# Will this change to a Trainium2 kernel pass its check?

The kernel runs 3 model parts in a row (fnetl, yuan, dsdec) on the 8 cores of one Trainium2 chip. It is written with Tile and Bass and kept as a source tree under src/, which a build step joins into one file. The check builds it, runs it in the instruction-level simulator with the race detector on, and compares the outputs with a reference. The source before the change passes.

## The change

~~~diff
--- a/src/common/constants.py
+++ b/src/common/constants.py
@@ -1,19 +1,19 @@
 import numpy as np
 from concourse import mybir
+from src.common.layout import vector
 from src.common.stream import Load
 COPY = mybir.ActivationFunctionType.Copy
 IDENT, TURN_Y, TURN_D, CAUSAL, BLOCKS = 0, 128, 256, 384, 512
 MASKED = -float(2**100)
 VECTORS = {}
 _COLUMNS = (
-    ("fnetl_g_a0", 8), ("fnetl_b_a0", 8), ("fnetl_b_m0up", 4), ("fnetl_b_m0down", 8), ("fnetl_g_b0", 8), ("fnetl_b_b0", 8),
-    ("yuan_g_a", 16), ("yuan_g_m", 16), ("dsdec_g_a", 16), ("dsdec_g_c", 4), ("dsdec_g_m", 16), ("dsdec_cos", 1), ("dsdec_sin", 1),
+    ("fnetl_g_a0", 8, 8), ("fnetl_b_a0", 8, 8), ("fnetl_b_m0up", 4, 4), ("fnetl_b_m0down", 8, 8), ("fnetl_g_b0", 8, 8), ("fnetl_b_b0", 8, 8),
+    ("yuan_g_a", 16, 8), ("yuan_g_m", 16, 8), ("dsdec_g_a", 16, 8), ("dsdec_g_m", 16, 8),
 )
 _at = 0
-for _name, _blocks in _COLUMNS:
-    VECTORS[_name] = (_at, _blocks)
+for _name, _blocks, _span in _COLUMNS:
+    VECTORS[_name] = (_at, _blocks, _span)
     _at += _blocks
-ROWS = _at
 def tables():
     t = np.zeros((128, 640), np.float32)
     t[:, :128] = np.eye(128)
@@ -26,22 +26,15 @@
         t[32 * b : 32 * b + 32, BLOCKS + b] = 1.0
     return t
 def vec(kit, name, first=0, count=None):
-    at, blocks = VECTORS[name]
-    return kit.arena["VEC"][:, at + first : at + first + (blocks if count is None else count)]
+    at, blocks, _ = VECTORS[name]
+    return kit.arena["VECB"][:, at + first : at + first + (blocks if count is None else count)]
+def vector_loads(kit, layer):
+    return [vector(kit, name, at, span) for name, (at, _, span) in VECTORS.items() if name.startswith(layer)]
 def start_tables(kit, engine):
-    a, ins, rows = kit.arena, kit.ins, kit.arena["VECR"]
+    a = kit.arena
     table = kit.nc.inline_tensor(tables(), name="tables")
     kit.stream.start(Load("IDF", a["IDF"], a["IDF"][:], table[:, 0:128]))
-    loads = [Load("TABF", a["TABF"], a["TABF"][:], table[:, 128:640])]
-    for name, (at, blocks) in VECTORS.items():
-        src = ins[name]
-        if name in ("dsdec_cos", "dsdec_sin"):
-            src = src[:, :].unsqueeze(1).to_broadcast([1, 4, 32])
-            dst = rows[at : at + 1, :].rearrange("a (r w) -> a r w", r=4)
-        else:
-            src, dst = src[:].rearrange("(r w) -> r w", w=128), rows[at : at + blocks, :]
-        loads.append(Load(name, rows, dst, src))
-    kit.stream.aside(engine, loads)
+    kit.stream.aside(engine, [Load("TABF", a["TABF"], a["TABF"][:], table[:, 128:640]), *vector_loads(kit, "fnetl")])
 def cast_tables(kit):
     nc, dve, a, hold = kit.nc, kit.dve, kit.arena, kit.stream.hold
     hold(nc.vector, "IDF")
@@ -49,12 +42,7 @@
     nc.vector.memset(a["ONES_B"][:], 1.0)
     nc.vector.memset(a["EPS"][:], 1e-6)
     return identity
-def turn_vectors(kit, bank):
-    nc, pe, dve, a = kit.nc, kit.pe, kit.dve, kit.arena
-    kit.stream.hold(nc.vector, "TABF")
-    nc.vector.tensor_copy(a["CB"][:, 128:640], a["TABF"][:])
-    kit.stream.hold(nc.tensor, "TABF")
-    turned = a.bank(bank, ROWS, dtype=mybir.dt.bfloat16)
-    pe.hold(nc.vector, pe.tick(nc.tensor.transpose(turned, a["VECR"][:ROWS, :], a["CB"][:ROWS, :ROWS])))
-    return dve.tick(nc.vector.tensor_copy(a["VEC"][:, :ROWS], turned))
+def cast_rest(kit):
+    kit.stream.hold(kit.nc.vector, "TABF")
+    kit.dve.tick(kit.nc.vector.tensor_copy(kit.arena["CB"][:, 128:640], kit.arena["TABF"][:]))
 
--- /dev/null
+++ b/src/common/layout.py
@@ -0,0 +1,16 @@
+from src.common.stream import Load
+def cols(block, span=8, size=1024):
+    first = size * (block // span)
+    return slice(first + block % span, first + size, span)
+def load(kit, place, name, pieces=1, *, span=8, key=None):
+    a, src, out = kit.arena[place], kit.ins[name], []
+    for first in range(0, src.shape[0], 128 * span):
+        whole = src[first : first + 128 * span, :].rearrange("(p k) f -> p k f", k=span)
+        at, step = first // 128, span // pieces
+        out += [Load(key or place, a, a[:, at + i : at + i + step, :], whole[:, i : i + step, :]) for i in range(0, span, step)]
+    return out
+def vector(kit, name, at, span=8):
+    src, vecb = kit.ins[name], kit.arena["VECB"]
+    blocks = src.shape[0] // 128
+    return Load(name, vecb, vecb[:, at : at + blocks].rearrange("p (h k) -> p h k", k=span), src[:].rearrange("(h p k) -> p h k", p=128, k=span))
+
--- a/src/common/plan.py
+++ b/src/common/plan.py
@@ -14,7 +14,8 @@
     "CB": ("K", 0, (128, 640), bf),
     "ONES_B": ("K", 1280, (128, 128), bf),
     "IDF": ("K", 1536, (128, 128), f32),
-    "VEC": ("K", 2048, (128, 114), f32),
+    "VECB": ("K", 2048, (128, 108), bf),
+    "TURN3": ("K", 2272, (128, 2), bf),
     "EPS": ("K", 2528, (128, 1), f32),
     "COS2": ("K", 2560, (128, 320), bf),
     "SIN2": ("K", 3200, (128, 320), bf),
@@ -29,7 +30,6 @@
     "PT": ("C", 4160, (128, 8, 2, 80), bf),
     "XO": ("C", 6720, (128, 1024), bf),
     "TABF": ("C", 8768, (128, 512), f32),
-    "VECR": ("C", 11328, (128, 128), bf),
     "CSN": ("C", 11584, (128, 2, 3, 128), bf),
     "Y0R": ("C", 13120, (128, 1024), bf),
     "WU1": ("D", 0, (128, 8, 512), bf),
@@ -46,8 +46,7 @@
     "X1B1": ("E", 27520, (128, 4, 80), bf),
     "X1R": ("E", 28160, (128, 8, 80), f32),
     "H1": ("E", 30720, (128, 4, 640), bf),
-    "FOLD": ("H", 0, (128, 4, 256), f32),
-    "BAB": ("E", 21760, (128, 8), bf),
+    "FOLD": ("H", 0, (128, 4, 256), bf),
     "Y0T": ("E", 35840, (128, 8, 80), bf),
     "WG": ("A", 0, (128, 16, 688), bf),
     "WU": ("A", 22016, (128, 16, 688), bf),
--- a/src/dsdec/loads.py
+++ b/src/dsdec/loads.py
@@ -1,6 +1,6 @@
+from src.common import constants, layout
 from src.common.stream import Load
-from src.dsdec.config import HID, KC, KD, MINE, TILES
-from src.yuan.loads import halves
+from src.dsdec.config import HID, KC, MINE, TILES
 def cache(kit):
     a, ins, out = kit.arena, kit.ins, []
     for b in range(MINE):
@@ -8,12 +8,22 @@
         out += [Load("LAT", a["LAT"], a["LAT"][:, b, t : t + 4], whole[:, t : t + 4]) for t in (0, 4)]
     rot = ins["dsdec_rot_past"][:, :, :].rearrange("b (p t) c -> p b t c", t=TILES)
     return out + [Load("ROT", a["ROT"], a["ROT"][:], rot)]
+def angles(kit):
+    t, out = kit.arena["TURN3"], []
+    for c, name in enumerate(("dsdec_cos", "dsdec_sin")):
+        out += [Load("TURN3", t, t[32 * h : 32 * h + 32, c : c + 1], kit.ins[name][:, :].rearrange("o e -> e o")) for h in range(2)]
+    return out
+def latent(kit, place, name):
+    return Load(place, kit.arena[place], kit.arena[place][:], kit.ins[name][:, :, :].rearrange("(p k) h e -> p k (h e)", k=KC))
 def plan(kit):
-    a, ins, out = kit.arena, kit.ins, cache(kit)
-    for place, name in (("WUK", "dsdec_w_uk"), ("WUV", "dsdec_w_uv")):
-        out.append(Load(place, a[place], a[place][:], ins[name][:, :, :].rearrange("(k p) h e -> p k (h e)", k=KC)))
-    out += halves(kit, "WQ3", "dsdec_w_q", KD) + halves(kit, "WKV", "dsdec_w_kv", KD, 1) + halves(kit, "WO3", "dsdec_w_o", 2)
-    out += halves(kit, "WG3", "dsdec_w_gate", KD, 4) + halves(kit, "WU3", "dsdec_w_up", KD, 4)
+    a, ins, out = kit.arena, kit.ins, constants.vector_loads(kit, "dsdec") + angles(kit) + cache(kit)
+    out += [latent(kit, "WUK", "dsdec_w_uk"), latent(kit, "WUV", "dsdec_w_uv")]
+    out += layout.load(kit, "WQ3", "dsdec_w_q") + layout.load(kit, "WKV", "dsdec_w_kv")
+    src = ins["dsdec_w_o"]
+    out += [Load("WO3", a["WO3"], a["WO3"][:, h, :], src[128 * h : 128 * h + 128, :]) for h in range(2)]
+    gate, up = layout.load(kit, "WG3", "dsdec_w_gate", 2), layout.load(kit, "WU3", "dsdec_w_up", 2)
+    for pair in zip(gate, up):
+        out += pair
     wd, src = a["WD3"], ins["dsdec_w_down"]
     out += [Load("WD3", wd, wd[:, k, :], src[128 * k : 128 * k + 128, :]) for k in range(5)]
     return out + [Load("WD3", wd, wd[: HID - 640, 5, :], src[640:HID, :])]
--- a/src/dsdec/new_token.py
+++ b/src/dsdec/new_token.py
@@ -1,4 +1,5 @@
 from concourse import mybir
+from src.common.layout import cols
 from src.dsdec.config import DOWN, KC, LATENT, MINE
 ACTF, ALU, BF = mybir.ActivationFunctionType, mybir.AluOpType, mybir.dt.bfloat16
 def run(kit, rows_bank, turned_bank, key_bank):
@@ -18,7 +19,7 @@
     dve.hold(nc.tensor, dve.tick(nc.vector.scalar_tensor_tensor(lat, rows[:, :LATENT], rate, a["GCR"][:, :], ALU.mult, ALU.mult)))
     turned = a.bank(turned_bank, 4 * KC, dtype=BF)
     for k in range(KC):
-        nc.tensor.transpose(turned[:, 4 * k : 4 * k + 3], a["LNB"][:MINE, 128 * k : 128 * k + 128], ident[:MINE, :MINE])
+        nc.tensor.transpose(turned[:, 4 * k : 4 * k + 3], a["LNB"][:MINE, cols(k, KC, LATENT)], ident[:MINE, :MINE])
     key = a.bank(key_bank, MINE, rows=64)
     ins = nc.tensor.matmul(key, a["M3S"][:DOWN, :], a["GQ"][:DOWN, 7, 30:33], start=True, stop=True)
     pe.hold(nc.vector, pe.tick(ins))
--- a/src/dsdec/stage_attend.py
+++ b/src/dsdec/stage_attend.py
@@ -1,5 +1,6 @@
 from concourse import mybir
 from src.common.constants import BLOCKS
+from src.common.layout import cols
 from src.dsdec import new_token
 from src.dsdec.config import KC, MINE, SCALE, TILES
 ACTF, ALU, AX, BF = mybir.ActivationFunctionType, mybir.AluOpType, mybir.AxisListType, mybir.dt.bfloat16
@@ -95,7 +96,7 @@
         act.hold(nc.tensor, mixed)
         turned = a.bank(7, KC * ROWS, dtype=BF)
         for k in range(KC):
-            ins = nc.tensor.transpose(turned[:, ROWS * k : ROWS * k + ROWS], a["CTX"][:ROWS, 128 * k : 128 * k + 128], a["CB"][:ROWS, :ROWS])
+            ins = nc.tensor.transpose(turned[:, ROWS * k : ROWS * k + ROWS], a["CTX"][:ROWS, cols(k, KC, 128 * KC)], a["CB"][:ROWS, :ROWS])
         pe.hold(nc.vector, pe.tick(ins))
         out = a["CS"][:].rearrange("p s (k h) -> p s k h", h=2)
         src = turned.rearrange("p (k r) -> p k r", r=32)[:, :, 0:16].rearrange("p k (s h) -> p s k h", h=2)
--- a/src/dsdec/stage_cache.py
+++ b/src/dsdec/stage_cache.py
@@ -1,5 +1,6 @@
 from concourse import mybir
-from src.common.constants import IDENT, TURN_D, vec
+from src.common.constants import IDENT, TURN_D
+from src.common.layout import cols
 from src.dsdec.config import KC, TILES
 ALU, BF = mybir.AluOpType, mybir.dt.bfloat16
 def turn_tiles(kit, banks, jobs):
@@ -22,21 +23,21 @@
     with kit.section("dsdec_prepare") as s:
         nc.vector.memset(a["QP"][:], 0.0)
         nc.vector.memset(a["QS"][:], 0.0)
-        turn = nc.vector.tensor_scalar_mul(a["M3"][:64, 64:128], a["CB"][:64, TURN_D : TURN_D + 64], vec(kit, "dsdec_sin")[:64])
+        turn = nc.vector.tensor_scalar_mul(a["M3"][:64, 64:128], a["CB"][:64, TURN_D : TURN_D + 64], a["TURN3"][:64, 1:2])
         dve.tick(turn)
         dve.chain()
-        m3, cos = a["M3"][:64, 0:64], vec(kit, "dsdec_cos")[:64]
+        m3, cos = a["M3"][:64, 0:64], a["TURN3"][:64, 0:1]
         dve.tick(nc.vector.scalar_tensor_tensor(m3, a["CB"][:64, IDENT : IDENT + 64], cos, a["M3"][:64, 64:128], ALU.mult, ALU.add))
         jobs = [(a["WUKT"][:, h, :], [a["WUK"][:, k, 128 * h : 128 * h + 128] for k in range(KC)], 128) for h in range(2)]
         turn_tiles(kit, (0, 1, 2, 3), jobs + sequence_jobs(kit, 0))
         s.ends(pe, *a.get("WUK", "LAT", "ROT", "CB"))
         s.ends(act, *a.get("WUKT", "LATT", "ROTT"))
-        s.ends(dve, *a.get("WUKT", "LATT", "ROTT", "QP", "QS", "M3", "VEC"))
+        s.ends(dve, *a.get("WUKT", "LATT", "ROTT", "QP", "QS", "M3", "TURN3"))
         s.ends_all(pe, act, dve)
 def sequence_jobs(kit, b):
     a, jobs = kit.arena, []
     for k in range(KC):
-        tiles = [a["LAT"][:, b, t, 128 * k : 128 * k + 128] for t in range(TILES)]
+        tiles = [a["LAT"][:, b, t, cols(k, KC, 128 * KC)] for t in range(TILES)]
         jobs.append((a["LATT"][:, k, b, :], tiles, 128))
     return jobs + [(a["ROTT"][:64, b, :], [a["ROT"][:, b, t, :] for t in range(TILES)], 64)]
 def turn_sequence(kit, b):
--- a/src/dsdec/stage_ffn.py
+++ b/src/dsdec/stage_ffn.py
@@ -1,4 +1,5 @@
 from concourse import mybir
+from src.common.layout import cols
 from src.dsdec import small_norm
 from src.dsdec.config import B, FT, KD, LAST
 ACTF, MULT = mybir.ActivationFunctionType, mybir.AluOpType.mult
@@ -35,12 +36,12 @@
         for m in range(KD):
             for k, (first, count) in enumerate(FT):
                 ins = nc.tensor.matmul(
-                    out[:, m, :], a["WD3"][:count, k, 128 * m : 128 * m + 128], a["HID3"][:count, k, :], start=k == 0, stop=k == len(FT) - 1
+                    out[:, m, :], a["WD3"][:count, k, cols(m)], a["HID3"][:count, k, :], start=k == 0, stop=k == len(FT) - 1
                 )
         pe.hold(nc.scalar, pe.tick(ins))
         act.tick(nc.scalar.copy(a["FS"][:], out))
         s.ends(pe, *a.get("GX", "GO", "CB", "SQ3", "ONES_B", "H3T", "WG3", "WU3", "HID3", "WD3"))
         s.ends(act, *a.get("SQ3", "LNR", "EPS", "SG3", "FS"))
-        s.ends(dve, *a.get("X4", "HT3", "H3T", "LNR", "VEC", "SG3", "HID3"))
+        s.ends(dve, *a.get("X4", "HT3", "H3T", "LNR", "VECB", "SG3", "HID3"))
         s.ends_all(pe, act, dve)
 
--- a/src/dsdec/stage_finish.py
+++ b/src/dsdec/stage_finish.py
@@ -17,7 +17,8 @@
             line, engine = (dve, nc.vector) if half else (act, nc.scalar)
             copy = nc.vector.tensor_copy if half else nc.scalar.copy
             pe.hold(engine, pe.tick(ins))
-            line.tick(copy(a["Y2R"][:B, 1024 * half : 1024 * half + 1024], rows))
+            out = a["Y2R"][:B, 1024 * half : 1024 * half + 1024].rearrange("r (p m) -> r m p", m=8)
+            line.tick(copy(out, rows.rearrange("r (m p) -> r m p", m=8)))
         s.ends(pe, *a.get("GF", "CB", "Y2T"))
         s.ends(act, a["Y2R"])
         s.ends(dve, *a.get("X4", "Y2T", "Y2R"))
--- a/src/dsdec/stage_out.py
+++ b/src/dsdec/stage_out.py
@@ -1,3 +1,4 @@
+from src.common.layout import cols
 from src.dsdec.config import B, KC, KD
 def run(kit):
     nc, a, pe, act, dve = kit.nc, kit.arena, kit.pe, kit.act, kit.dve
@@ -15,7 +16,7 @@
         for m in range(KD):
             for head in range(2):
                 ins = nc.tensor.matmul(
-                    out[:, m, :], a["WO3"][:, head, 128 * m : 128 * m + 128], a["MX3"][:, head, :], start=head == 0, stop=head == 1
+                    out[:, m, :], a["WO3"][:, head, cols(m)], a["MX3"][:, head, :], start=head == 0, stop=head == 1
                 )
         pe.hold(nc.scalar, pe.tick(ins))
         act.tick(nc.scalar.copy(a["OS"][:], out))
--- a/src/dsdec/stage_queries.py
+++ b/src/dsdec/stage_queries.py
@@ -41,6 +41,6 @@
         act.tick(nc.scalar.copy(out, by_owner(turned)))
         s.ends(pe, *a.get("SQ3", "ONES_B", "H3T", "WQ3", "WKV", "WUKT", "QB", "M3"))
         s.ends(act, *a.get("GX", "SQ3", "LNR", "EPS", "QB", "QS"))
-        s.ends(dve, *a.get("GX", "HT3", "H3T", "LNR", "VEC", "QS"))
+        s.ends(dve, *a.get("GX", "HT3", "H3T", "LNR", "VECB", "QS"))
         s.ends_all(pe, act, dve)
 
--- a/src/fnetl/dft.py
+++ b/src/fnetl/dft.py
@@ -1,4 +1,5 @@
 from concourse import mybir
+from src.common.layout import cols
 from src.fnetl.config import KD, KT, ROWS
 BANK_OF = {m: (1 + m // 3, 160 * (m % 3)) for m in range(KD)}
 V_BANKS = (4, 5)
@@ -21,7 +22,7 @@
         for m in range(KD):
             bank, at = BANK_OF[m]
             ins = nc.tensor.matmul(
-                a.bank(bank, 160, at=at), a["X"][:, i, 128 * m : 128 * m + 128], ctt[:, i, :],
+                a.bank(bank, 160, at=at), a["X"][:, i, cols(m)], ctt[:, i, :],
                 start=i == 0 and m % 3 == 0, stop=i == KT - 1, skip_group_check=True,
             )
             if i == KT - 1 and (m % 3 == 2 or m == KD - 1):
@@ -44,18 +45,19 @@
         return a.bank(V_BANKS[m // 4], ROWS, at=ROWS * (m % 4))
     for m in range(KD):
         nc.tensor.matmul(
-            value(m), a["XO"][:80, 128 * m : 128 * m + 128], ident[:80, :80], start=m % 4 == 0, stop=False, skip_group_check=True
+            value(m), a["XO"][:80, cols(m)], ident[:80, :80], start=m % 4 == 0, stop=False, skip_group_check=True
         )
     for k in range(KD):
         if k % 3 == 0:
             line, count = ready[BANK_OF[k][0]]
             line.hold(nc.tensor, count)
         for c, place in enumerate(("CD", "SD")):
-            hold(nc.tensor, f"{place}{k}")
+            if k % 2 == 0:
+                hold(nc.tensor, f"{place}{k}")
             last = k == KD - 1 and c == 1
             for m in range(KD):
                 ins = nc.tensor.matmul(
-                    value(m), a[place][:, k, 128 * m : 128 * m + 128], pt[:, k, c, :], start=False, stop=last, skip_group_check=True
+                    value(m), a[place][:, k, cols(m)], pt[:, k, c, :], start=False, stop=last, skip_group_check=True
                 )
                 if last and m % 4 == 3:
                     pe.tick(ins)
--- a/src/fnetl/loads.py
+++ b/src/fnetl/loads.py
@@ -1,15 +1,14 @@
+from src.common import constants, layout
 from src.common.stream import Load
 from src.fnetl.config import KD, KF, KT
 def plan(kit):
     a, ins = kit.arena, kit.ins
     out = [Load(f"CT{c}", a["CT"], a["CT"][:80, c, :], ins[name][:, :]) for c, name in enumerate(("fnetl_cos_t", "fnetl_sin_t"))]
     out += [Load(f"X{i}", a["X"], a["X"][:, i, :], ins["fnetl_x"][128 * i : 128 * i + 128, :]) for i in range(KT)]
-    for k in range(KD):
+    for k in range(0, KD, 2):
         for place, name in (("CD", "fnetl_cos_d"), ("SD", "fnetl_sin_d")):
-            out.append(Load(f"{place}{k}", a[place], a[place][:, k, :], ins[name][128 * k : 128 * k + 128, :]))
-    for place, name, blocks in (("WU1", "fnetl_w_m0up", KD), ("WD1", "fnetl_w_m0down", KF)):
-        whole = ins[name][:, :].rearrange("(k p) f -> p k f", k=blocks)
-        for half in (slice(0, blocks // 2), slice(blocks // 2, blocks)):
-            out.append(Load(place, a[place], a[place][:, half, :], whole[:, half, :]))
-    return out
+            rows = ins[name][:, :].rearrange("(p k) f -> p k f", k=KD)
+            out.append(Load(f"{place}{k}", a[place], a[place][:, k : k + 2, :], rows[:, k : k + 2, :]))
+    out += layout.load(kit, "WU1", "fnetl_w_m0up", 2)
+    return out + layout.load(kit, "WD1", "fnetl_w_m0down", 2, span=KF)
 
--- a/src/fnetl/stage_ffn.py
+++ b/src/fnetl/stage_ffn.py
@@ -1,11 +1,14 @@
 from concourse import mybir
 from src.common import fold, norm
 from src.common.constants import vec
+from src.common.layout import cols
 from src.fnetl.config import KD, KF, ROWS
 from src.yuan.prepare import FoldHalves
 GELU, ALU = mybir.ActivationFunctionType.Gelu_apprx_tanh, mybir.AluOpType
 HALF = 4 * ROWS
 BIAS_BANK = 7
+def hidden(m):
+    return cols(m, KF, 128 * KF)
 def residual(kit):
     nc, a, dve, pool = kit.nc, kit.arena, kit.dve, kit.pool
     both = a["STAT"][:, 0:KD]
@@ -16,14 +19,10 @@
     pool.tick(nc.gpsimd.tensor_tensor(a["X1R"][:], a["X1R"][:], norm.along(both, ROWS), ALU.add))
 def hidden_bias(kit):
     nc, a, pe, dve = kit.nc, kit.arena, kit.pe, kit.dve
-    column, out = a["BAB"], a["STAT"][:, KD : KD + KF]
-    dve.hold(nc.tensor, dve.tick(nc.vector.tensor_copy(column[:], vec(kit, "fnetl_b_a0"))))
-    sums = a.bank(BIAS_BANK, KF)
+    column, out, sums = vec(kit, "fnetl_b_a0"), a["STAT"][:, KD : KD + KF], a.bank(BIAS_BANK, KF)
     for m in range(KF):
         for k in range(KD):
-            ins = nc.tensor.matmul(
-                sums[:, m : m + 1], a["WU1"][:, k, 128 * m : 128 * m + 128], column[:, k : k + 1], start=k == 0, stop=k == KD - 1
-            )
+            ins = nc.tensor.matmul(sums[:, m : m + 1], a["WU1"][:, k, hidden(m)], column[:, k : k + 1], start=k == 0, stop=k == KD - 1)
     pe.hold(nc.vector, pe.tick(ins))
     return dve.tick(nc.vector.tensor_tensor(out, sums, vec(kit, "fnetl_b_m0up"), ALU.add)), out
 def up(kit, bias_done, bias):
@@ -36,9 +35,11 @@
             for k in range(4):
                 for h in range(2):
                     ins = nc.tensor.matmul(
-                        a.bank(2 * m + h, HALF), a["WU1"][:, 4 * part + k, 128 * m : 128 * m + 128], got[:, 4 * h : 4 * h + 4, k, :],
+                        a.bank(2 * m + h, HALF), a["WU1"][:, 4 * part + k, hidden(m)], got[:, 4 * h : 4 * h + 4, k, :],
                         start=part == 0 and k == 0, stop=part == 1 and k == 3,
                     )
+            if part == 0 and m == 0:
+                pe.tick(ins)
             if part == 1:
                 pe.hold(nc.scalar, pe.tick(ins))
                 for h in range(2):
@@ -58,7 +59,7 @@
                 act.hold(nc.tensor, filled[k])
             for h, bank in enumerate(banks):
                 ins = nc.tensor.matmul(
-                    a.bank(bank, HALF), a["WD1"][:, k, 128 * m : 128 * m + 128], a["H1"][:, k, HALF * h : HALF * h + HALF],
+                    a.bank(bank, HALF), a["WD1"][:, k, cols(m)], a["H1"][:, k, HALF * h : HALF * h + HALF],
                     start=k == 0, stop=k == KF - 1,
                 )
         full = pe.tick(ins)
@@ -84,13 +85,16 @@
         nc.scalar.preload_act_table(GELU)
         filled = up(kit, bias_done, bias)
         kit.stream.feed(until="WV", after=(pe, 2))
-        kit.stream.feed(30)
-        s.ends(pe, *a.get("IN0", "IN1", "WU1", "BAB"))
-        halves = FoldHalves(kit, "WV")
-        down(kit, s, filled, halves.step)
+        kit.stream.feed(24)
+        s.ends(pe, *a.get("IN0", "IN1", "WU1"))
+        for place in ("WK", "WQ"):
+            halves = FoldHalves(kit, place)
+            for k in range(KD):
+                halves.step(k)
+        down(kit, s, filled, FoldHalves(kit, "WV").step)
         nc.scalar.preload_act_table_set(norm.TABLES)
-        s.ends(pe, *a.get("H1", "WD1"))
-        s.ends(act, *a.get("H1", "STAT", "WV", "FOLD", "VEC"))
-        s.ends(dve, *a.get("STAT", "VEC", "BAB", "WV", "FOLD"))
+        s.ends(pe, *a.get("H1", "WD1", "VECB"))
+        s.ends(act, *a.get("H1", "STAT"))
+        s.ends(dve, *a.get("STAT", "VECB", "WK", "WQ", "WV", "FOLD"))
         s.ends_all(pe, act, dve)
 
--- a/src/fnetl/stage_norm.py
+++ b/src/fnetl/stage_norm.py
@@ -28,9 +28,9 @@
         for m in range(KD):
             ins = nc.tensor.transpose(rows[:, 128 * m : 128 * m + 128], a["Y0T"][:, m, :], a["CB"][:, :128])
         pe.hold(nc.scalar, pe.tick(ins))
-        act.tick(nc.scalar.copy(a["Y0R"][:ROWS, :], rows))
+        act.tick(nc.scalar.copy(a["Y0R"][:ROWS, :].rearrange("r (p m) -> r m p", m=KD), rows.rearrange("r (m p) -> r m p", m=KD)))
         s.ends(pe, *a.get("CB", "IDF", "X1R", "IN0", "IN1", "VB", "SQ", "SQ2", "ONES_B", "Y0T"))
         s.ends(act, *a.get("VB", "VS", "CV", "SQ", "LNR", "Y0T", "Y0R", "EPS", "SQ2"))
-        s.ends(dve, *a.get("VB", "VS", "CV", "LNR", "Y0T", "VEC"))
+        s.ends(dve, *a.get("VB", "VS", "CV", "LNR", "Y0T", "VECB"))
         s.ends_all(pe, act, dve)
 
--- a/src/fnetl/stage_rows.py
+++ b/src/fnetl/stage_rows.py
@@ -7,10 +7,11 @@
     nc, a, pe, act, dve = kit.nc, kit.arena, kit.pe, kit.act, kit.dve
     with kit.section("fnetl_rows") as s:
         constants.start_tables(kit, nc.scalar)
-        kit.stream.feed(until="WQ")
+        kit.stream.feed(until="WD1")
         nc.scalar.preload_act_table_set(norm.TABLES)
         identity = constants.cast_tables(kit)
-        full = dft.own_sums(kit, identity, lambda: constants.turn_vectors(kit, 0))
+        full = dft.own_sums(kit, identity, lambda: constants.cast_rest(kit))
+        kit.stream.hold(nc.vector, "fnetl_g_a0")
         banks = [a.bank(b, 320) for b in dft.V_BANKS]
         dve.chain()
         count, rate = norm.centered(kit, full, banks, [a.bank(6, 80), a.bank(7, 80)], vec(kit, "fnetl_g_a0"))
@@ -20,8 +21,8 @@
             out = a[f"X1B{h}"]
             dve.tick(nc.vector.tensor_tensor(out[:], a["CV"][:, 4 * h : 4 * h + 4, :], norm.over(rate, 4), MULT))
             s.ends(dve, out)
-        s.ends(pe, *a.get("CB", "CT", "CTT", "X", "XO", "CD", "SD", "PT", "VECR", "VB", "SQ", "ONES_B"))
+        s.ends(pe, *a.get("CB", "CT", "CTT", "X", "XO", "CD", "SD", "PT", "VB", "SQ", "ONES_B"))
         s.ends(act, *a.get("PT", "VB", "VS", "CV", "SQ", "LNR", "EPS"))
-        s.ends(dve, *a.get("IDF", "CB", "TABF", "VEC", "ONES_B", "EPS", "CTT", "PT", "VB", "VS", "CV", "LNR"))
+        s.ends(dve, *a.get("IDF", "CB", "TABF", "VECB", "ONES_B", "EPS", "CTT", "PT", "VB", "VS", "CV", "LNR"))
         s.ends_all(pe, act, dve)
 
--- a/src/schedule.py
+++ b/src/schedule.py
@@ -38,7 +38,6 @@
     nc.scalar.dma_start(a["XO"][:80, :], kit.ins["fnetl_x"][bass.ds(row, fnetl_config.ROWS), :])
     stage_rows.run(kit)
     gather_halves(kit, "X1B")
-    prepare.fold_keys_and_queries(kit)
     stage_ffn.run(kit)
     scatter_parts(kit)
     stage_norm.run(kit)
--- a/src/yuan/loads.py
+++ b/src/yuan/loads.py
@@ -1,9 +1,6 @@
+from src.common import constants, layout
 from src.common.stream import Load
-from src.yuan.config import HID, KD
-def halves(kit, place, name, blocks, pieces=2):
-    a, whole = kit.arena[place], kit.ins[name][:, :].rearrange("(k p) f -> p k f", k=blocks)
-    step = blocks // pieces
-    return [Load(place, a, a[:, i : i + step, :], whole[:, i : i + step, :]) for i in range(0, blocks, step)]
+from src.yuan.config import HID
 def angles(kit):
     out, csn = [], kit.arena["CSN"]
     for c, name in enumerate(("yuan_cos", "yuan_sin")):
@@ -13,12 +10,17 @@
             out.append(Load("CSN", csn, csn[:80, c, 2, half], src[240:320, :]))
     return out
 def plan(kit):
-    qk = halves(kit, "WK", "yuan_w_k", KD) + halves(kit, "WQ", "yuan_w_q", KD)
-    out = qk + angles(kit) + halves(kit, "WV", "yuan_w_v", KD) + halves(kit, "WO", "yuan_w_o", 2)
-    gate, up = (halves(kit, place, name, KD, 4) for place, name in (("WG", "yuan_w_gate"), ("WU", "yuan_w_up")))
+    out = constants.vector_loads(kit, "yuan_g_a")
+    for place, name in (("WK", "yuan_w_k"), ("WQ", "yuan_w_q"), ("WV", "yuan_w_v")):
+        out += layout.load(kit, place, name)
+    out += angles(kit)
+    wo, src = kit.arena["WO"], kit.ins["yuan_w_o"]
+    out += [Load("WO", wo, wo[:, h, :], src[128 * h : 128 * h + 128, :]) for h in range(2)]
+    gate, up = layout.load(kit, "WG", "yuan_w_gate", 2), layout.load(kit, "WU", "yuan_w_up", 2)
     for pair in zip(gate, up):
         out += pair
-    a, src = kit.arena["WDN"], kit.ins["yuan_w_down"]
-    out += [Load("WDN", a, a[:, k, :], src[128 * k : 128 * k + 128, :]) for k in range(5)]
-    return out + [Load("WDN", a, a[: HID - 640, 5, :], src[640:HID, :])]
+    out += constants.vector_loads(kit, "yuan_g_m")
+    wd, src = kit.arena["WDN"], kit.ins["yuan_w_down"]
+    out += [Load("WDN", wd, wd[:, k, :], src[128 * k : 128 * k + 128, :]) for k in range(5)]
+    return out + [Load("WDN", wd, wd[: HID - 640, 5, :], src[640:HID, :])]
 
--- a/src/yuan/prepare.py
+++ b/src/yuan/prepare.py
@@ -5,27 +5,14 @@
 RING = 4
 class FoldHalves:
     def __init__(self, kit, place):
-        self.kit, self.w, self.added = kit, kit.arena[place], []
-        kit.stream.hold(kit.nc.scalar, place)
+        self.kit, self.w = kit, kit.arena[place]
+        kit.stream.hold(kit.nc.vector, place, "yuan_g_a")
     def step(self, k):
         kit, nc, w = self.kit, self.kit.nc, self.w
         gain, high = vec(kit, "yuan_g_a"), kit.arena["FOLD"][:, k % RING, :]
-        if k >= RING:
-            kit.dve.hold(nc.scalar, self.added[k - RING])
-        scaled = kit.act.tick(nc.scalar.mul(high, w[:, k + KZ, :], gain[:, k + KZ : k + KZ + 1]))
-        kit.act.hold(nc.vector, scaled)
-        low = nc.vector.scalar_tensor_tensor(w[:, k, :], w[:, k, :], gain[:, k : k + 1], high, ALU.mult, ALU.add)
-        self.added.append(kit.dve.tick(low))
-def fold_keys_and_queries(kit):
-    nc, a, act, dve = kit.nc, kit.arena, kit.act, kit.dve
-    with kit.section("yuan_fold") as s:
-        for place in ("WK", "WQ"):
-            halves = FoldHalves(kit, place)
-            for k in range(KZ):
-                halves.step(k)
-            dve.hold(nc.scalar)
-        s.ends(act, *a.get("WK", "WQ", "FOLD", "VEC"))
-        s.ends(dve, *a.get("WK", "WQ", "FOLD", "VEC"))
+        kit.dve.tick(nc.vector.tensor_scalar_mul(high, w[:, k + KZ, :], gain[:, k + KZ : k + KZ + 1]))
+        kit.dve.chain()
+        kit.dve.tick(nc.vector.scalar_tensor_tensor(w[:, k, :], w[:, k, :], gain[:, k : k + 1], high, ALU.mult, ALU.add))
 def turn_angles(kit, bank):
     nc, a, pe, dve = kit.nc, kit.arena, kit.pe, kit.dve
     with kit.section("yuan_angles") as s:
--- a/src/yuan/stage_attention.py
+++ b/src/yuan/stage_attention.py
@@ -1,18 +1,19 @@
 from src.common import evacuate
+from src.common.layout import cols
 from src.yuan import attend, project
 from src.yuan.config import KD, ROWS
 def run(kit):
     nc, a, pe, act, dve = kit.nc, kit.arena, kit.pe, kit.act, kit.dve
     with kit.section("yuan_attention") as s:
         turned, v_done = project.run(kit)
-        kit.stream.feed(64, after=(pe, 2))
+        kit.stream.feed(40, after=(pe, 2))
         s.ends(pe, *a.get("GZ", "GZC", "WK", "WQ", "WV"))
         s.ends(kit.pool, *a.get("GZ", "GZC"))
         mixed = attend.run(kit, turned, v_done)
         act.hold(nc.tensor, mixed[-1])
         def product(m, out):
             for h in range(2):
-                ins = nc.tensor.matmul(out, a["WO"][:, h, 128 * m : 128 * m + 128], a["MIX"][:, h, :], start=h == 0, stop=h == 1)
+                ins = nc.tensor.matmul(out, a["WO"][:, h, cols(m)], a["MIX"][:, h, :], start=h == 0, stop=h == 1)
             return ins
         evacuate.by_receiver(kit, s, KD, (0, 1, 2, 3, 5, 6), product, per_part=8, tokens=ROWS)
         s.ends(pe, *a.get("AB", "QK", "V", "P", "PTT", "MIX", "WO", "CB"))
--- a/src/yuan/stage_ffn.py
+++ b/src/yuan/stage_ffn.py
@@ -1,5 +1,6 @@
 from concourse import mybir
 from src.common import evacuate, norm
+from src.common.layout import cols
 from src.yuan.config import FT, KD, ROWS, T
 SILU, MULT = mybir.ActivationFunctionType.Silu, mybir.AluOpType.mult
 BANKS = ((0, 1), (2, 3), (4, 5), (6, 7))
@@ -19,7 +20,7 @@
             return ins
         for m in range(4):
             ins = products(m, 0)
-        kit.stream.feed(12, after=(pe, pe.tick(ins)))
+        kit.stream.feed(until="WO3", after=(pe, pe.tick(ins)))
         for m, (first, count) in enumerate(FT):
             if m >= 4:
                 dve.hold(nc.tensor, made[m - 4])
@@ -32,15 +33,15 @@
             n = act.tick(nc.scalar.activation(gated, a.bank(BANKS[m % 4][0], T, rows=count), SILU))
             act.hold(nc.vector, n)
             made.append(dve.tick(nc.vector.tensor_tensor(a["HID"][:count, m, :], gated, a.bank(BANKS[m % 4][1], T, rows=count), MULT)))
-            kit.stream.feed(8, after=(pe, full))
         s.ends(pe, *a.get("IN0", "IN1", "WG", "WU"))
+        kit.stream.feed(21, after=(pe, full))
         nc.scalar.preload_act_table_set(norm.TABLES)
         def product(m, out):
             for k, (first, count) in enumerate(FT):
                 if m == 0:
                     dve.hold(nc.tensor, made[k])
                 ins = nc.tensor.matmul(
-                    out, a["WDN"][:count, k, 128 * m : 128 * m + 128], a["HID"][:count, k, :], start=k == 0, stop=k == len(FT) - 1
+                    out, a["WDN"][:count, k, cols(m)], a["HID"][:count, k, :], start=k == 0, stop=k == len(FT) - 1
                 )
             return ins
         dve.hold(nc.tensor, made[2])
--- a/src/yuan/stage_finish.py
+++ b/src/yuan/stage_finish.py
@@ -18,7 +18,8 @@
             for j in range(KZ):
                 ins = nc.tensor.transpose(rows[:, 128 * j : 128 * j + 128], a["Y1T"][:, KZ * part + j, :], a["CB"][:, :128])
             pe.hold(nc.scalar, pe.tick(ins))
-            act.tick(nc.scalar.copy(a["Y1R"][:ROWS, 1024 * part : 1024 * part + 1024], rows))
+            out = a["Y1R"][:ROWS, 1024 * part : 1024 * part + 1024].rearrange("r (p m) -> r m p", m=KZ)
+            act.tick(nc.scalar.copy(out, rows.rearrange("r (m p) -> r m p", m=KZ)))
         s.ends(pe, *a.get("IN0", "IN1", "X2", "Y1T", "CB", "IDF"))
         s.ends(act, *a.get("Y1T", "Y1X", "Y1R"))
         s.ends(dve, *a.get("Y1T", "Y1X"))
--- a/src/yuan/stage_norm.py
+++ b/src/yuan/stage_norm.py
@@ -32,6 +32,6 @@
             s.ends(dve, out)
         s.ends(pe, *a.get("IN0", "IN1", "Y0T", "SQ2", "ONES_B", "CB"))
         s.ends(act, *a.get("SQ2", "LNR", "EPS"))
-        s.ends(dve, *a.get("X2", "HT", "LNR", "VEC"))
+        s.ends(dve, *a.get("X2", "HT", "LNR", "VECB"))
         s.ends_all(pe, act, dve)
 
~~~

## Review

The diff replaces stream.feed counts and adds a pe.tick in src/fnetl/stage_ffn.py. Which lines of src call feed, hold, aside or start on the stream?

~~~text
$ grep -rnE 'stream\.|def (feed|hold|aside|start|tick|chain)|hold\(nc\.(sync|gpsimd)|loads\.plan|\.plan\(' src
src/schedule.py:22:    kit.stream.plan(fnetl_loads.plan(kit), yuan_loads.plan(kit), dsdec_loads.plan(kit))
src/schedule.py:26:    assert not kit.stream.pending, kit.stream.pending[0].key
src/schedule.py:68:        kit.stream.feed(until="WD3")
src/common/section.py:9:        self.kit.stream.enter(self)
src/common/lines.py:6:    def tick(self, instruction):
src/common/lines.py:10:    def hold(self, engine, count=None):
src/common/lines.py:12:    def chain(self):
src/common/stream.py:21:    def feed(self, size=None, *, until=None, after=None):
src/common/stream.py:30:    def aside(self, engine, loads):
src/common/stream.py:37:    def start(self, load):
src/common/stream.py:47:    def hold(self, engine, *keys):
src/common/constants.py:31:def start_tables(kit, engine):
src/common/constants.py:34:    kit.stream.start(Load("IDF", a["IDF"], a["IDF"][:], table[:, 0:128]))
src/common/constants.py:44:    kit.stream.aside(engine, loads)
src/common/constants.py:46:    nc, dve, a, hold = kit.nc, kit.dve, kit.arena, kit.stream.hold
src/common/constants.py:54:    kit.stream.hold(nc.vector, "TABF")
src/common/constants.py:56:    kit.stream.hold(nc.tensor, "TABF")
src/fnetl/stage_rows.py:10:        kit.stream.feed(until="WQ")
src/fnetl/stage_ffn.py:12:    dve.hold(nc.gpsimd, dve.tick(nc.vector.tensor_tensor(both, vec(kit, "fnetl_b_a0"), vec(kit, "fnetl_b_m0down"), ALU.add)))
src/fnetl/stage_ffn.py:86:        kit.stream.feed(until="WV", after=(pe, 2))
src/fnetl/stage_ffn.py:87:        kit.stream.feed(30)
src/fnetl/dft.py:6:    nc, a, pe, act, dve, hold = kit.nc, kit.arena, kit.pe, kit.act, kit.dve, kit.stream.hold
src/yuan/stage_ffn.py:22:        kit.stream.feed(12, after=(pe, pe.tick(ins)))
src/yuan/stage_ffn.py:35:            kit.stream.feed(8, after=(pe, full))
src/yuan/stage_attention.py:8:        kit.stream.feed(64, after=(pe, 2))
src/yuan/prepare.py:9:        kit.stream.hold(kit.nc.scalar, place)
~~~

The grep gave the feed lines of src and placed feed, aside, start and hold in src/common/stream.py at lines 21 to 47; it did not show their bodies. What does a size count, what does until match, and what semaphores do the loads raise?

~~~text
$ cat -n src/common/stream.py | sed -n '1,65p'
1	from collections import namedtuple
2	RING = 8
3	Load = namedtuple("Load", "key target dst src")
4	Ticket = namedtuple("Ticket", "section sem value")
5	def kilobytes(load):
6	    return load.dst.free_nbytes() / 1024
7	class Stream:
8	    def __init__(self, tc):
9	        self.nc = tc.nc
10	        self.sems = [tc.alloc_semaphore(f"stream_{i}") for i in range(RING)]
11	        self.counts = [0] * RING
12	        self.turn = 0
13	        self.section = None
14	        self.pending, self.tickets = [], {}
15	        self.side, self.side_count = tc.alloc_semaphore("stream_side"), 0
16	    def enter(self, section):
17	        self.section, self.counts, self.side_count = section, [0] * RING, 0
18	    def plan(self, *lists):
19	        for loads in lists:
20	            self.pending += loads
21	    def feed(self, size=None, *, until=None, after=None):
22	        if after:
23	            after[0].hold(self.nc.sync, after[1])
24	        if until:
25	            size = sum(map(kilobytes, self.pending[: 1 + max(i for i, x in enumerate(self.pending) if x.key == until)]))
26	        while self.pending and size >= kilobytes(self.pending[0]) - 0.01:
27	            load = self.pending.pop(0)
28	            size -= kilobytes(load)
29	            self.start(load)
30	    def aside(self, engine, loads):
31	        for load in loads:
32	            engine.dma_start(load.dst, load.src).then_inc(self.side, 16)
33	        self.side_count += 16 * len(loads)
34	        for load in loads:
35	            self.section.at(self.side, self.side_count, (load.target,))
36	            self.tickets[load.key] = [Ticket(self.section, self.side, self.side_count)]
37	    def start(self, load):
38	        engine = self.nc.sync
39	        i = self.turn % RING
40	        self.turn += 1
41	        if self.counts[i]:
42	            engine.wait_ge(self.sems[i], self.counts[i])
43	        engine.dma_start(load.dst, load.src).then_inc(self.sems[i], 16)
44	        self.counts[i] += 16
45	        self.section.at(self.sems[i], self.counts[i], (load.target,))
46	        self.tickets.setdefault(load.key, []).append(Ticket(self.section, self.sems[i], self.counts[i]))
47	    def hold(self, engine, *keys):
48	        for ticket in (t for key in keys for t in self.tickets[key]):
49	            if ticket.section is self.section:
50	                engine.wait_ge(ticket.sem, ticket.value)
~~~

The feed grep pointed to src/schedule.py lines 22, 26 and 68 for the plan and the last feed. In which order do the stages run there?

~~~text
$ cat -n src/schedule.py | sed -n '1,80p'
1	from concourse import bass, mybir
2	from src.common.kit import Kit
3	from src.dsdec import config as dsdec_config
4	from src.dsdec import loads as dsdec_loads
5	from src.dsdec import stage_attend, stage_cache, stage_out, stage_queries
6	from src.dsdec import stage_ffn as dsdec_ffn
7	from src.dsdec import stage_finish as dsdec_finish
8	from src.fnetl import config as fnetl_config
9	from src.fnetl import loads as fnetl_loads
10	from src.fnetl import stage_ffn, stage_norm, stage_rows
11	from src.yuan import config as yuan_config
12	from src.yuan import loads as yuan_loads
13	from src.yuan import prepare, stage_attention, stage_finish
14	from src.yuan import stage_ffn as yuan_ffn
15	from src.yuan import stage_norm as yuan_norm
16	def spec():
17	    return {**fnetl_config.SPEC, **yuan_config.SPEC, **dsdec_config.SPEC}
18	def flat(t):
19	    return t[:].rearrange("p m t -> p (m t)")
20	def run(tc, ins, outs):
21	    kit = Kit(tc, ins, outs)
22	    kit.stream.plan(fnetl_loads.plan(kit), yuan_loads.plan(kit), dsdec_loads.plan(kit))
23	    fnetl(kit)
24	    yuan(kit)
25	    dsdec(kit)
26	    assert not kit.stream.pending, kit.stream.pending[0].key
27	def gather_halves(kit, name):
28	    kit.exchange.gather(*((flat(kit.arena[f"{name}{part}"]), kit.arena[f"IN{part}"][:]) for part in range(2)))
29	def scatter_parts(kit):
30	    kit.exchange.scatter(*((kit.arena[f"OUT{part}"][:], kit.arena[f"IN{part}"][:]) for part in range(2)))
31	def send_rows(kit, rows, out, count, width):
32	    whole = kit.nc.dram_tensor(f"rows_{width}", [8 * count, width], mybir.dt.bfloat16)
33	    kit.exchange.gather((rows[:count, :], whole[:, :]), pattern="R p f -> S (R p) f")
34	    kit.nc.sync.dma_start(out[:, :], whole[:, :])
35	def fnetl(kit):
36	    nc, a = kit.nc, kit.arena
37	    row = nc.scalar.partition_id() * fnetl_config.ROWS
38	    nc.scalar.dma_start(a["XO"][:80, :], kit.ins["fnetl_x"][bass.ds(row, fnetl_config.ROWS), :])
39	    stage_rows.run(kit)
40	    gather_halves(kit, "X1B")
41	    prepare.fold_keys_and_queries(kit)
42	    stage_ffn.run(kit)
43	    scatter_parts(kit)
44	    stage_norm.run(kit)
45	def yuan(kit):
46	    a = kit.arena
47	    kit.exchange.gather((flat(a["ZN"]), a["GZ"][:]))
48	    prepare.turn_angles(kit, 0)
49	    send_rows(kit, a["Y0R"], kit.outs[0], 80, 1024)
50	    stage_attention.run(kit)
51	    scatter_parts(kit)
52	    yuan_norm.run(kit)
53	    gather_halves(kit, "H2T")
54	    yuan_ffn.run(kit)
55	    scatter_parts(kit)
56	    stage_cache.prepare_weights(kit)
57	    stage_finish.run(kit)
58	def dsdec(kit):
59	    nc, a, exchange = kit.nc, kit.arena, kit.exchange
60	    exchange.gather((flat(a["Y1X"]), a["GX"][:]))
61	    m3s_key_rows(kit)
62	    stage_cache.turn_sequence(kit, 1)
63	    send_rows(kit, a["Y1R"], kit.outs[1], 40, 2048)
64	    stage_queries.run(kit)
65	    exchange.scatter((a["QS"][:], a["GQ"][:]))
66	    stage_cache.turn_sequence(kit, 2)
67	    with kit.section("dsdec_weights"):
68	        kit.stream.feed(until="WD3")
69	    stage_attend.run(kit)
70	    exchange.scatter((a["CS"][:], a["GC"][:]))
71	    stage_out.run(kit)
72	    exchange.gather((flat(a["OS"]), a["GO"][:]))
73	    dsdec_ffn.run(kit)
74	    exchange.gather((flat(a["FS"]), a["GF"][:]))
75	    dsdec_finish.run(kit)
76	    nc.sync.dma_start(kit.outs[2][:, :], a["Y2R"][:24, :])
77	def m3s_key_rows(kit):
78	    nc, a = kit.nc, kit.arena
79	    nc.vector.memset(a["M3S"][:], 0.0)
80	    nc.scalar.dma_start(a["M3S"][8:72, :], a["M3"][:64, 0:64])
~~~

The grep placed the call of stream.enter at src/common/section.py line 9, and the diff edits many s.ends lists. How do s.ends and the stream use the recorded readers and writers of a tile?

~~~text
$ cat -n src/common/section.py | sed -n '1,50p'
1	class Section:
2	    def __init__(self, kit, name):
3	        self.kit, self.done = kit, {}
4	        self.guard = kit.tc.tile_critical(name=name, done=self.done)
5	    def __enter__(self):
6	        for line in self.kit.lines:
7	            line.n = 0
8	        self.kit.arena.touched.clear()
9	        self.kit.stream.enter(self)
10	        self.guard.__enter__()
11	        return self
12	    def ends(self, line, *tensors):
13	        self.at(line.sem, line.n, tensors)
14	    def ends_all(self, *lines):
15	        for line in lines:
16	            self.ends(line, *(self.kit.arena.banks[i] for i in sorted(self.kit.arena.touched)))
17	    def at(self, sem, value, tensors):
18	        self.done.setdefault((sem, value), []).extend(t[:] for t in tensors)
19	    def __exit__(self, *exc):
20	        for line in self.kit.lines:
21	            if line.n:
22	                self.at(line.sem, line.n, ())
23	        return self.guard.__exit__(*exc)
~~~

The diff replaces VEC by VECB, removes VECR and BAB, adds TURN3 and makes FOLD bfloat16 in src/common/plan.py. Which regions and byte ranges hold these tiles, who else lies there, and how big are they?

~~~text
$ cat -n src/common/plan.py | sed -n '1,80p'
1	from concourse import mybir
2	bf, f32 = mybir.dt.bfloat16, mybir.dt.float32
3	REGIONS = {
4	    "K": 7168,
5	    "A": 44032,
6	    "B": 32768,
7	    "C": 24576,
8	    "D": 16384,
9	    "F": 27648,
10	    "H": 14336,
11	    "E": 45056,
12	}
13	PLACES = {
14	    "CB": ("K", 0, (128, 640), bf),
15	    "ONES_B": ("K", 1280, (128, 128), bf),
16	    "IDF": ("K", 1536, (128, 128), f32),
17	    "VEC": ("K", 2048, (128, 114), f32),
18	    "EPS": ("K", 2528, (128, 1), f32),
19	    "COS2": ("K", 2560, (128, 320), bf),
20	    "SIN2": ("K", 3200, (128, 320), bf),
21	    "M3": ("K", 3840, (128, 128), bf),
22	    "STAT": ("K", 4096, (128, 64), f32),
23	    "LNR": ("K", 4352, (128, 160), f32),
24	    "X": ("A", 0, (128, 5, 1024), bf),
25	    "CD": ("A", 10240, (128, 8, 1024), bf),
26	    "SD": ("A", 26624, (128, 8, 1024), bf),
27	    "CT": ("C", 0, (128, 2, 640), bf),
28	    "CTT": ("C", 2560, (128, 5, 160), bf),
29	    "PT": ("C", 4160, (128, 8, 2, 80), bf),
30	    "XO": ("C", 6720, (128, 1024), bf),
31	    "TABF": ("C", 8768, (128, 512), f32),
32	    "VECR": ("C", 11328, (128, 128), bf),
33	    "CSN": ("C", 11584, (128, 2, 3, 128), bf),
34	    "Y0R": ("C", 13120, (128, 1024), bf),
35	    "WU1": ("D", 0, (128, 8, 512), bf),
36	    "WD1": ("D", 8192, (128, 4, 1024), bf),
37	    "OUT0": ("E", 0, (128, 8, 320), bf),
38	    "OUT1": ("E", 5120, (128, 8, 320), bf),
39	    "IN0": ("E", 10240, (128, 8, 320), bf),
40	    "IN1": ("E", 15360, (128, 8, 320), bf),
41	    "VS": ("E", 20480, (128, 8, 80), f32),
42	    "VB": ("E", 37120, (128, 8, 80), bf),
43	    "CV": ("E", 23040, (128, 8, 80), f32),
44	    "SQ": ("E", 25600, (128, 8, 80), bf),
45	    "X1B0": ("E", 26880, (128, 4, 80), bf),
46	    "X1B1": ("E", 27520, (128, 4, 80), bf),
47	    "X1R": ("E", 28160, (128, 8, 80), f32),
48	    "H1": ("E", 30720, (128, 4, 640), bf),
49	    "FOLD": ("H", 0, (128, 4, 256), f32),
50	    "BAB": ("E", 21760, (128, 8), bf),
51	    "Y0T": ("E", 35840, (128, 8, 80), bf),
52	    "WG": ("A", 0, (128, 16, 688), bf),
53	    "WU": ("A", 22016, (128, 16, 688), bf),
54	    "WQ": ("B", 0, (128, 16, 256), bf),
55	    "WK": ("B", 8192, (128, 16, 256), bf),
56	    "WV": ("B", 16384, (128, 16, 256), bf),
57	    "WO": ("B", 24576, (128, 2, 2048), bf),
58	    "WDN": ("C", 0, (128, 6, 2048), bf),
59	    "GZ": ("E", 10240, (128, 8, 320), bf),
60	    "GZC": ("E", 15360, (128, 8, 320), bf),
61	    "ZN": ("E", 20480, (128, 8, 40), bf),
62	    "AB": ("E", 21120, (128, 2, 2, 320), bf),
63	    "H2T0": ("E", 21120, (128, 8, 40), bf),
64	    "H2T1": ("E", 21760, (128, 8, 40), bf),
65	    "QK": ("E", 23680, (128, 4, 320), bf),
66	    "Y1T": ("E", 23680, (128, 16, 40), bf),
67	    "V": ("E", 26240, (128, 3, 256), bf),
68	    "P": ("E", 27776, (128, 2, 3, 320), bf),
69	    "HID": ("E", 27776, (128, 6, 320), bf),
70	    "Y1R": ("E", 27776, (128, 2048), bf),
71	    "PTT": ("E", 31616, (128, 2, 3, 320), bf),
72	    "SG": ("E", 31872, (128, 2, 320), f32),
73	    "MIX": ("E", 37120, (128, 2, 320), bf),
74	    "X2": ("E", 38400, (128, 16, 40), f32),
75	    "HT": ("E", 40960, (128, 16, 40), f32),
76	    "SQ2": ("E", 43520, (128, 16, 40), bf),
77	    "WG3": ("A", 0, (128, 16, 684), bf),
78	    "WU3": ("A", 21888, (128, 16, 684), bf),
79	    "LATT": ("B", 0, (128, 4, 3, 1024), bf),
80	    "ROTT": ("B", 24576, (128, 3, 1024), bf),
~~~

The listing of src/common/stream.py showed that a feed of a size pops whole loads only while they fit, and that Stream.hold waits only for tickets of the current section; VECB ends at byte 2264, before TURN3. Open hazards: WDN loads moved past feed(40), the counts at pe 2, tiles in regions H and A. Does the product over WDN, in the hunk of src/yuan/stage_ffn.py, wait for its loads?

~~~text
$ cat -n src/yuan/stage_ffn.py | sed -n '1,60p'
1	from concourse import mybir
2	from src.common import evacuate, norm
3	from src.yuan.config import FT, KD, ROWS, T
4	SILU, MULT = mybir.ActivationFunctionType.Silu, mybir.AluOpType.mult
5	BANKS = ((0, 1), (2, 3), (4, 5), (6, 7))
6	def run(kit):
7	    nc, a, pe, act, dve = kit.nc, kit.arena, kit.pe, kit.act, kit.dve
8	    with kit.section("yuan_ffn") as s:
9	        parts = [a[f"IN{part}"][:].rearrange("p r (k t) -> p r k t", k=KD // 2) for part in range(2)]
10	        made = []
11	        def products(m, part):
12	            first, count = FT[m]
13	            for k in range(KD // 2):
14	                for bank, name in zip(BANKS[m % 4], ("WG", "WU")):
15	                    ins = nc.tensor.matmul(
16	                        a.bank(bank, T, rows=count), a[name][:, KD // 2 * part + k, first : first + count], parts[part][:, :, k, :],
17	                        start=part == 0 and k == 0, stop=part == 1 and k == KD // 2 - 1,
18	                    )
19	            return ins
20	        for m in range(4):
21	            ins = products(m, 0)
22	        kit.stream.feed(12, after=(pe, pe.tick(ins)))
23	        for m, (first, count) in enumerate(FT):
24	            if m >= 4:
25	                dve.hold(nc.tensor, made[m - 4])
26	                products(m, 0)
27	            full = pe.tick(products(m, 1))
28	            pe.hold(nc.scalar, full)
29	            if m >= 2:
30	                dve.hold(nc.scalar, made[m - 2])
31	            gated = a["SG"][:count, m % 2, :]
32	            n = act.tick(nc.scalar.activation(gated, a.bank(BANKS[m % 4][0], T, rows=count), SILU))
33	            act.hold(nc.vector, n)
34	            made.append(dve.tick(nc.vector.tensor_tensor(a["HID"][:count, m, :], gated, a.bank(BANKS[m % 4][1], T, rows=count), MULT)))
35	            kit.stream.feed(8, after=(pe, full))
36	        s.ends(pe, *a.get("IN0", "IN1", "WG", "WU"))
37	        nc.scalar.preload_act_table_set(norm.TABLES)
38	        def product(m, out):
39	            for k, (first, count) in enumerate(FT):
40	                if m == 0:
41	                    dve.hold(nc.tensor, made[k])
42	                ins = nc.tensor.matmul(
43	                    out, a["WDN"][:count, k, 128 * m : 128 * m + 128], a["HID"][:count, k, :], start=k == 0, stop=k == len(FT) - 1
44	                )
45	            return ins
46	        dve.hold(nc.tensor, made[2])
47	        evacuate.by_receiver(kit, s, KD, (4, 5, 6, 7, 0, 1, 2, 3), product, per_part=8, tokens=ROWS)
48	        s.ends(pe, *a.get("HID", "WDN"))
49	        s.ends(act, a["SG"])
50	        s.ends(dve, *a.get("SG", "HID"))
51	        s.ends_all(pe, act, dve)
~~~

Line 47 of src/yuan/stage_ffn.py calls evacuate.by_receiver with a product over WDN, and src/schedule.py lines 50 to 54 put attention before that stage. Does by_receiver wait on the stream before it calls product, and on which engine counts does it hold?

~~~text
$ cat -n src/common/evacuate.py | sed -n '1,40p'
1	from src.common import fold
2	def by_receiver(kit, s, blocks, banks, product, *, per_part, tokens):
3	    nc, a, pe = kit.nc, kit.arena, kit.pe
4	    left = []
5	    for m in range(blocks):
6	        bank = banks[m % len(banks)]
7	        if m >= len(banks):
8	            line, count = left[m - len(banks)]
9	            line.hold(nc.tensor, count)
10	        out = a.bank(bank, 8 * tokens)
11	        ins = product(m, out)
12	        line, engine = (kit.dve, nc.vector) if m % 2 else (kit.act, nc.scalar)
13	        copy = nc.vector.tensor_copy if m % 2 else nc.scalar.copy
14	        pe.hold(engine, pe.tick(ins))
15	        part = fold.part_view(kit, m // per_part, per_part)
16	        left.append((line, line.tick(copy(part[:, :, m % per_part, :], out.rearrange("p (s t) -> p s t", s=8)))))
17	        if m % per_part == per_part - 1:
18	            s.ends(kit.act, a[f"OUT{m // per_part}"])
19	            s.ends(kit.dve, a[f"OUT{m // per_part}"])
~~~

The sizes that the feeds subtract come from the dst of each load, and feed(24) now begins with the angles of src/yuan/loads.py. How many CSN loads are there, of how many bytes each, before the WO and WG loads?

~~~text
$ cat -n src/yuan/loads.py | sed -n '1,30p'
1	from src.common.stream import Load
2	from src.yuan.config import HID, KD
3	def halves(kit, place, name, blocks, pieces=2):
4	    a, whole = kit.arena[place], kit.ins[name][:, :].rearrange("(k p) f -> p k f", k=blocks)
5	    step = blocks // pieces
6	    return [Load(place, a, a[:, i : i + step, :], whole[:, i : i + step, :]) for i in range(0, blocks, step)]
7	def angles(kit):
8	    out, csn = [], kit.arena["CSN"]
9	    for c, name in enumerate(("yuan_cos", "yuan_sin")):
10	        src = kit.ins[name]
11	        for half in (slice(0, 64), slice(64, 128)):
12	            out.append(Load("CSN", csn, csn[:120, c, 0:2, half], src[0:240, :].rearrange("(i p) e -> p i e", i=2)))
13	            out.append(Load("CSN", csn, csn[:80, c, 2, half], src[240:320, :]))
14	    return out
15	def plan(kit):
16	    qk = halves(kit, "WK", "yuan_w_k", KD) + halves(kit, "WQ", "yuan_w_q", KD)
17	    out = qk + angles(kit) + halves(kit, "WV", "yuan_w_v", KD) + halves(kit, "WO", "yuan_w_o", 2)
18	    gate, up = (halves(kit, place, name, KD, 4) for place, name in (("WG", "yuan_w_gate"), ("WU", "yuan_w_up")))
19	    for pair in zip(gate, up):
20	        out += pair
21	    a, src = kit.arena["WDN"], kit.ins["yuan_w_down"]
22	    out += [Load("WDN", a, a[:, k, :], src[128 * k : 128 * k + 128, :]) for k in range(5)]
23	    return out + [Load("WDN", a, a[: HID - 640, 5, :], src[640:HID, :])]
~~~

No line of src/yuan/stage_ffn.py or by_receiver waits on the stream before PE reads WDN, and the CSN loads sum to 2*2*(256+128) = 1536 bytes. Still open are region placements: feed(until="WO3") runs inside yuan_ffn with WG, WU, HID and WDN live. Where do the tiles of src/common/plan.py after line 80 lie, in regions A, B, H and F?

~~~text
$ cat -n src/common/plan.py | sed -n '77,135p'
77	    "WG3": ("A", 0, (128, 16, 684), bf),
78	    "WU3": ("A", 21888, (128, 16, 684), bf),
79	    "LATT": ("B", 0, (128, 4, 3, 1024), bf),
80	    "ROTT": ("B", 24576, (128, 3, 1024), bf),
81	    "WD3": ("C", 0, (128, 6, 2048), bf),
82	    "WQ3": ("D", 0, (128, 16, 384), bf),
83	    "WKV": ("D", 12288, (128, 16, 72), bf),
84	    "LAT": ("F", 0, (128, 3, 8, 512), bf),
85	    "ROT": ("F", 24576, (128, 3, 8, 64), bf),
86	    "WUK": ("H", 0, (128, 4, 256), bf),
87	    "WUV": ("H", 2048, (128, 4, 256), bf),
88	    "WUKT": ("H", 4096, (128, 2, 512), bf),
89	    "WO3": ("H", 6144, (128, 2, 2048), bf),
90	    "GCR": ("K", 4992, (3, 512), bf),
91	    "M3S": ("K", 6016, (128, 64), bf),
92	    "GO": ("E", 0, (128, 8, 384), bf),
93	    "GX": ("E", 10240, (128, 8, 384), bf),
94	    "GF": ("E", 10240, (128, 8, 384), bf),
95	    "SQ3": ("E", 20480, (128, 16, 24), bf),
96	    "H3T": ("E", 21248, (128, 16, 24), bf),
97	    "HT3": ("E", 22016, (128, 16, 24), f32),
98	    "QB": ("E", 24960, (128, 4, 24), bf),
99	    "QS": ("E", 25152, (128, 8, 36), bf),
100	    "GQ": ("E", 25728, (128, 8, 36), bf),
101	    "CS": ("E", 26304, (128, 8, 24), bf),
102	    "GC": ("E", 26688, (128, 8, 24), bf),
103	    "MX3": ("E", 27072, (128, 2, 24), bf),
104	    "LNT": ("E", 27168, (128, 5, 3), bf),
105	    "PD": ("E", 27200, (128, 3), bf),
106	    "Y2R": ("E", 27776, (128, 2048), bf),
107	    "PR": ("E", 31872, (128, 1040), bf),
108	    "FS": ("E", 31872, (128, 16, 24), bf),
109	    "PRT": ("E", 33952, (128, 9, 96), bf),
110	    "HID3": ("E", 33952, (128, 6, 24), bf),
111	    "SG3": ("E", 34240, (128, 6, 24), f32),
112	    "Y2T": ("E", 34816, (128, 16, 24), bf),
113	    "CTX": ("E", 35680, (128, 512), bf),
114	    "X4": ("E", 36704, (128, 16, 24), f32),
115	    "DR": ("E", 40960, (128, 576), f32),
116	    "OS": ("E", 40960, (128, 16, 24), bf),
117	    "LNB": ("E", 43264, (128, 512), bf),
118	    "Y1X": ("E", 44288, (128, 16, 24), bf),
119	    "QP": ("K", 6144, (128, 5, 3, 32), bf),
120	}
~~~

The hunk of src/dsdec/stage_cache.py passes TURN3, and those of src/yuan/prepare.py pass VECB columns, bfloat16 where VEC was float32, as the per-partition scalar. Do the lines of lib/concourse on tensor_scalar operands demand a float32 scalar?

~~~text
$ grep -rnE '(scalar|bias|scale).{0,60}(float32|fp32|FP32|F32|dtype)|(float32|fp32|FP32|dtype).{0,60}(scalar1|scalar0|scalar operand|per-partition|bias)' lib/concourse
(library or docs, not printed)
~~~

The PE reads of WDN in yuan_ffn may lack an order against DMA writes issued in the same section, which matters according to what tile_critical adds, the call in src/common/section.py line 4. What do the pages say of waits inside a critical section?

~~~text
$ grep -rnE 'tile_critical|race detect|happens.before' docs
(library or docs, not printed)
~~~

Line 118 of 02-tile.md says that Tile puts no waits between one instruction of a tile_critical body and another, so WDN stays unordered. The scalar of bfloat16 could be refused earlier. Does the Vector page of docs/trainium-docs/engines state which dtypes a pointer scalar may have?

~~~text
$ grep -rnE '([Ss]calar|operand|pointer|column|\[P, 1\]).{0,120}(bf16|bfloat16|BF16|own dtype|any dtype|must be (fp32|float32|FP32))|(bf16|bfloat16|BF16).{0,80}(scalar1|scalar0|pointer|scalar AP|scalar operand)' docs/trainium-docs/engines/02-vector-engine.md
(nothing)
~~~

The last grep matched nothing, so those lines did not show which scalar dtypes the Vector engine takes; that point stays open. The feed counts settle WDN: feed(40) leaves 3.71875 KB after the first WDN piece, too little for the 4 KB second. Does the check report the WDN reads of yuan_ffn as a data race?

## Verdict

1. The change retimes the loads. After WV, feed(24) takes CSN 1.5 KB (2*2*(256+128) bytes), WO 8 KB and two WG/WU pieces of 4*688*2 = 5504 bytes, 5.375 KB each; 24-9.5-10.75 = 3.75 leaves no room for a third.
2. feed(40) in attention takes six pieces (32.25), yuan_g_m (16*2 bytes, 0.03125) and one WDN piece (4), leaving 3.71875. Five WDN pieces stay pending.
3. Before, feed(30) took WO and four pieces (29.5), and feed(64) the other four (21.5) plus WDN (24): all of WDN was started in attention, an earlier section, whose done dict lists it (stream.py:45, section.py:17-18).
4. Now feed(until="WO3") issues WDN pieces 1 to 5 inside yuan_ffn. product reads WDN on PE with dve.hold; by_receiver adds line.hold. stream.py:47-50 is not called there, and by 02-tile.md line 118 Tile puts no waits between one instruction of a critical body and another. Nothing orders PE after those DMAs: this weighs most and should fire as a data race.
5. VECB ends at 2048+216 = 2264, below TURN3 at 2272, which ends before EPS at 2528: closed.
6. The folds hold their weights and yuan_g_a (prepare.py hunk): closed for the load order.
7. Open: the bfloat16 pointer scalars of VECB and TURN3, and the tolerance of FOLD in bfloat16. Both weigh less than step 4.

Forecast: data race.

## The check

~~~text
tile_stack_fnetl_yuan_dsdec.py: 40 modules, 1538 lines
E   concourse.bass_interp.WorkerRaceCondition: Worker process crashed during simulation: 1 (exit code 1), 2 (exit code 1), 3 (exit code 1), 4 (exit code 1), 5 (exit code 1), 6 (exit code 1), 7 (exit code 1), 8 (exit code 1)
E   Worker 1 raised bass_rust.RaceCondition: Single-core race (core 0)
E   READ(timed_kernel/WDN_108) without proper synchronization with prior op WRITE(timed_kernel/WDN_108) that updates stream_7 to 96, but this READ only waited on stream_7 >= 80. The prior op is SDMA packets on HWDGE queue of SP (qSPDynamicHW) engines 0,1,2,3,4,5,6,7,8,9,10,11,12,13,14,15 (#48 on engine 0).
E   Prior Instruction I-1470 :  SP DMACopy wait:S[stream_6]>=96 out=[dt.bfloat16@timed_kernel/WDN_108_set+2048:[[12288, 128], [1, 2048]]] in=[dt.bfloat16@yuan_w_down_set+262144:[[2048, 128], [1, 2048]]] queue=qSPDynamicHW mode=Copy oob_is_err=True cce_op=AluOpType.bypass single_packet=False ant_dge_precooked=True  update:S[stream_7]+=16 layer=timed_kernel
E   Current Instruction I-1686 :  PE Matmult wait:S[line_dve]>=129 out=[dt.float32@bank4_set:[[512, 128], [1, 320]]] in=[dt.bfloat16@timed_kernel/HID_1534_set+320:[[1920, 128], [1, 320]], dt.bfloat16@timed_kernel/WDN_108_set+2048:[[12288, 128], [8, 128]]] start_tensor_calc=False stop_tensor_calc=False tile_size=(128, 128) tile_position=(0, 0)  layer=timed_kernel
E   Prior WRITE AP: PhysicalAccessPattern(ap=[[12288, 128], [1, 2048]], offset=2048, dtype=dt.bfloat16, dynamic_ap_info=None, memref='timed_kernel/WDN_108', memsetref='timed_kernel/WDN_108_set', shape_register=None, bass_ap=None)
E   Current READ AP: PhysicalAccessPattern(ap=[[12288, 128], [8, 128]], offset=2048, dtype=dt.bfloat16, dynamic_ap_info=None, memref='timed_kernel/WDN_108', memsetref='timed_kernel/WDN_108_set', shape_register=None, bass_ap=None)
E   Shadow view of prior WRITE:969
E   Shadow view of current READ:1113
E   Prior Instruction Traceback:
E     File "test_sim_stack_fnetl_yuan_dsdec.py", line 1161, in test_tile_stack_fnetl_yuan_dsdec
E       _rtest()
E     File "test_sim_stack_fnetl_yuan_dsdec.py", line 867, in test_tile_stack_fnetl_yuan_dsdec
E       _ret = tile_stack_fnetl_yuan_dsdec_kernel(tc, ins, outs)
E     File "src/main.py:5, in tile_stack_fnetl_yuan_dsdec_kernel
E       schedule__run(tc, ins, outs)
E     File "src/schedule.py:24, in schedule__run
E       schedule__yuan(kit)
E     File "src/schedule.py:53, in schedule__yuan
E       yuan_stage_ffn__run(kit)
E     File "src/yuan/stage_ffn.py:23, in yuan_stage_ffn__run
E       kit.stream.feed(until="WO3", after=(pe, pe.tick(ins)))
E     File "src/common/stream.py:29, in feed
E       self.start(load)
E     File "src/common/stream.py:43, in start
E       engine.dma_start(load.dst, load.src).then_inc(self.sems[i], 16)
E   Current Instruction Traceback:
E     File "test_sim_stack_fnetl_yuan_dsdec.py", line 1161, in test_tile_stack_fnetl_yuan_dsdec
E       _rtest()
E     File "test_sim_stack_fnetl_yuan_dsdec.py", line 867, in test_tile_stack_fnetl_yuan_dsdec
E       _ret = tile_stack_fnetl_yuan_dsdec_kernel(tc, ins, outs)
E     File "src/main.py:5, in tile_stack_fnetl_yuan_dsdec_kernel
E       schedule__run(tc, ins, outs)
E     File "src/schedule.py:24, in schedule__run
E       schedule__yuan(kit)
E     File "src/schedule.py:53, in schedule__yuan
E       yuan_stage_ffn__run(kit)
E     File "src/yuan/stage_ffn.py:48, in yuan_stage_ffn__run
E       common_evacuate__by_receiver(kit, s, yuan_config__KD, (4, 5, 6, 7, 0, 1, 2, 3), product, per_part=8, tokens=yuan_config__ROWS)
E     File "src/common/evacuate.py:11, in common_evacuate__by_receiver
...
E     File "src/yuan/stage_ffn.py:43, in product
E       ins = nc.tensor.matmul(
E   caused by RuntimeError: in instruction I-1686: OpDebugInfo(OpDebugInfoData { op_name: None, tensorizer_id: None, filename: Some("tile_stack_fnetl_yuan_dsdec.py"), lineno: Some(1405), bass_funcname: Some("yuan_stage_ffn__run.<locals>.product"), kernel_name: Some("test_tile_stack_fnetl_yuan_dsdec:timed_kernel"), 
E   (The other workers' errors are in this exception's `raised`, and on stderr.)
1 failed
~~~

## Finding the cause

The check answered with a data race: the read of WDN at element offset 2048, piece 1, on PE was unordered against the stream_7 write started by feed(until="WO3"). How do the lines around that feed and the product now stand, and where just before by_receiver does a stream hold fit?

~~~text
$ cat -n src/yuan/stage_ffn.py | sed -n '18,54p'
18	                        start=part == 0 and k == 0, stop=part == 1 and k == KD // 2 - 1,
19	                    )
20	            return ins
21	        for m in range(4):
22	            ins = products(m, 0)
23	        kit.stream.feed(until="WO3", after=(pe, pe.tick(ins)))
24	        for m, (first, count) in enumerate(FT):
25	            if m >= 4:
26	                dve.hold(nc.tensor, made[m - 4])
27	                products(m, 0)
28	            full = pe.tick(products(m, 1))
29	            pe.hold(nc.scalar, full)
30	            if m >= 2:
31	                dve.hold(nc.scalar, made[m - 2])
32	            gated = a["SG"][:count, m % 2, :]
33	            n = act.tick(nc.scalar.activation(gated, a.bank(BANKS[m % 4][0], T, rows=count), SILU))
34	            act.hold(nc.vector, n)
35	            made.append(dve.tick(nc.vector.tensor_tensor(a["HID"][:count, m, :], gated, a.bank(BANKS[m % 4][1], T, rows=count), MULT)))
36	        s.ends(pe, *a.get("IN0", "IN1", "WG", "WU"))
37	        kit.stream.feed(21, after=(pe, full))
38	        nc.scalar.preload_act_table_set(norm.TABLES)
39	        def product(m, out):
40	            for k, (first, count) in enumerate(FT):
41	                if m == 0:
42	                    dve.hold(nc.tensor, made[k])
43	                ins = nc.tensor.matmul(
44	                    out, a["WDN"][:count, k, cols(m)], a["HID"][:count, k, :], start=k == 0, stop=k == len(FT) - 1
45	                )
46	            return ins
47	        dve.hold(nc.tensor, made[2])
48	        evacuate.by_receiver(kit, s, KD, (4, 5, 6, 7, 0, 1, 2, 3), product, per_part=8, tokens=ROWS)
49	        s.ends(pe, *a.get("HID", "WDN"))
50	        s.ends(act, a["SG"])
51	        s.ends(dve, *a.get("SG", "HID"))
52	        s.ends_all(pe, act, dve)
~~~

The lines printed show feed(until="WO3") at line 23, the product over WDN at line 44 and, before by_receiver at line 48, only a hold on dve at line 47. A hold of PE on the WDN tickets is inserted there. Does the kernel then pass the race detector and match the reference?

The message names a PE Matmult, I-1686, that reads WDN at element offset 2048 (piece 1) having waited for stream_7 >= 80, while the SP DMACopy I-1470 that writes those bytes raises stream_7 to 96. The change cut the attention feed from 64 to 40 KB: six WG/WU pieces (6*5.375), yuan_g_m (0.03125) and one WDN piece (4) leave 3.71875 KB, so WDN pieces 1 to 5 are started by feed(until="WO3") at src/yuan/stage_ffn.py line 23. That is inside yuan_ffn, whose product at line 44 reads WDN without a hold on the stream. Before, all six pieces were started in attention, an earlier section, whose done dict lists WDN. No stream hold came with the move into the section.

~~~diff
--- a/src/yuan/stage_ffn.py
+++ b/src/yuan/stage_ffn.py
@@ -45,6 +45,7 @@
                 )
             return ins
         dve.hold(nc.tensor, made[2])
+        kit.stream.hold(nc.tensor, "WDN")
         evacuate.by_receiver(kit, s, KD, (4, 5, 6, 7, 0, 1, 2, 3), product, per_part=8, tokens=ROWS)
         s.ends(pe, *a.get("HID", "WDN"))
         s.ends(act, a["SG"])
~~~

PE waits for the five WDN tickets of yuan_ffn before its first product, so the reported race should disappear. SP needs only the PE counts reached before that wait, so a deadlock is unlikely. The kernel likely passes; the bfloat16 scalars and the bfloat16 FOLD remain the unproved points.

~~~text
tile_stack_fnetl_yuan_dsdec.py: 40 modules, 1539 lines
Relative error of output 0 in the simulator: 2.732e-03
Relative error of output 1 in the simulator: 6.245e-03
Relative error of output 2 in the simulator: 6.803e-03
1 passed
~~~

## Why

The change cuts the attention feed from 64 to 40 KB; by the load sizes one of six WDN pieces fits there, so pieces 1 to 5 are started by feed(until="WO3") in src/yuan/stage_ffn.py, inside section yuan_ffn. PE's product reads them in that section without a wait on their tickets. The check raised RaceCondition: I-1686, a PE Matmult, read piece 1 having waited for stream_7 >= 80, while the SP DMACopy I-1470 raises it to 96. Adding kit.stream.hold(nc.tensor, "WDN") before by_receiver made the check pass, which bears out the missing wait; no run restored the larger feed. In these runs, PE's reads of WDN held where each piece was started in an earlier section or PE waited on its ticket, and failed where pieces started in the reading section had no such wait.

Read before the verdict: src/common/stream.py:1-65, src/schedule.py:1-80, src/common/section.py:1-50, src/common/plan.py:1-80, src/yuan/stage_ffn.py:1-60, src/common/evacuate.py:1-40, src/yuan/loads.py:1-30, src/common/plan.py:77-135.
